# Will this change to a Trainium2 kernel pass its check?

The kernel runs 3 model parts in a row (w2v, aftf, olmo1) on the 8 cores of one Trainium2 chip. It is written with Tile and Bass and kept as a source tree under src/, which a build step joins into one file. The check builds it, runs it in the instruction-level simulator with the race detector on, and compares the outputs with a reference. The source before the change passes.

## The change

~~~diff
--- a/src/aftf/plan.py
+++ b/src/aftf/plan.py
@@ -1,6 +1,5 @@
 from src.common import tables
 from src.common.base import BF16, KT, P
-from src.common.warm import warm
 from src.aftf import own
 from src.aftf.config import OWN, TOKENS, VECTORS
 from src.aftf.features import Features
@@ -44,17 +43,15 @@
         self.own.second_norm()
         self.env.links.gather_halves(land, self.own.h)
         self.shared = SharedMlp(self.env, self.own.space.over(), self.weights, land, self.env.cols["aftf_b_mup"])
-    def mlp(self, land, fold, sends):
+    def mlp(self, land, fold, rest):
         env, m = self.env, self.shared
         m.biases()
         fold.step(18)
-        first = m.up()
-        env.stream.more(3, first)
-        sends(first)
+        env.stream.more(3, m.up())
         fold.step(4)
         m.down()
         m.send(land)
-        warm(env, 2, 4.0)
+        rest()
         fold.step(20)
         y = env.hold.tile([P, KT, OWN], BF16, "y1")
         env.stream.more(1, m.add_up(land, self.own.z, y))
--- a/src/common/exchange.py
+++ b/src/common/exchange.py
@@ -46,14 +46,12 @@
         for arm in self.env.tc.SwitchCoreId([ENG.Pool], n=ARMS):
             if arm.logical % CORES == 0:
                 self.cc.wait_inc(sem, count * engines_into_first(arm), acquire=lands)
-    def store(self, pairs, sent=None, behind=None):
+    def store(self, out, land, sent, behind=None):
         env = self.env
         for arm in env.tc.SwitchCoreId([ENG.Pool], n=ARMS):
             if arm.logical % CORES == 0:
-                if sent:
-                    self.cc.wait_inc(sent[0], sent[1] * engines_into_first(arm), acquire=[land for _, land in pairs])
-                for out, land in pairs:
-                    wait_for(env, env.nc.gpsimd.dma_start(out, land), behind)
+                self.cc.wait_inc(sent[0], sent[1] * engines_into_first(arm), acquire=[land])
+                wait_for(env, env.nc.gpsimd.dma_start(out, land), behind)
 @contextmanager
 def session(env, lands, sems):
     with env.tc.collective(replica_groups=ALL, shared_outs=lands.all(), sems=sems) as cc:
--- a/src/common/lands.py
+++ b/src/common/lands.py
@@ -2,25 +2,24 @@
 def halves(space, name):
     return [space.tile([P, CORES, KT // 2, 64], BF16, f"{name}{i}") for i in range(2)]
 class FirstLands:
-    def __init__(self, env):
+    def __init__(self, env, y0):
         space = env.arena.space("lands")
         self.mix = space.tile([P, CORES, 160], BF16, "land_mix")
         self.h1 = space.tile([P, CORES, KT, 64], BF16, "land_h1")
         self.mix1 = space.tile([P, CORES, 64], BF16, "land_mix1")
-        self.odd = env.nc.dram_tensor("land_odd", [512, D], BF16)[:, :]
+        self.y0 = y0
     def all(self):
-        return [*(t[:] for t in (self.mix, self.h1, self.mix1)), self.odd]
+        return [*(t[:] for t in (self.mix, self.h1, self.mix1)), self.y0]
 class SecondLands:
-    def __init__(self, env):
+    def __init__(self, env, y0):
         nc, space = env.nc, env.arena.space("lands")
         self.h2 = halves(space, "land_h2")
         self.share = [space.tile([P, CORES, KT // 2 * 64], BF16, f"land_part{i}") for i in range(2)]
         self.unit = halves(space, "land_unit")
         self.y2 = [t[:].rearrange("p r k t -> p r (k t)") for t in self.h2]
-        self.even = nc.dram_tensor("land_even", [512, D], BF16)[:, :]
-        self.tail = nc.dram_tensor("land_tail", [256, D], BF16)[:, :]
+        self.y0 = y0
         self.y1 = nc.dram_tensor("land_y1", [512, D], BF16)[:, :]
         self.res = nc.dram_tensor("land_res", [512, 256], BF16)[:, :]
     def all(self):
-        return [*(t[:] for t in (*self.h2, *self.unit, *self.share)), self.even, self.tail, self.y1, self.res]
+        return [*(t[:] for t in (*self.h2, *self.unit, *self.share)), self.y0, self.y1, self.res]
 
--- a/src/schedule.py
+++ b/src/schedule.py
@@ -1,7 +1,7 @@
 from contextlib import ExitStack
 from src.aftf.plan import Aftf
 from src.common.arena import SIDE, SLOTS, Arena
-from src.common.base import BF16, ENG, P
+from src.common.base import BF16, D, ENG, P
 from src.common.columns import Columns
 from src.common.consts import Consts
 from src.common.env import Env
@@ -25,7 +25,8 @@
     with ExitStack() as stack:
         env = begin(stack, tc, ins, outs)
         w2v, aftf, olmo1 = W2v(env), Aftf(env), Olmo1(env)
-        with session(env, FirstLands(env), 4) as lands:
+        y0 = env.nc.dram_tensor("land_y0", [1280, D], BF16)[:, :]
+        with session(env, FirstLands(env, y0), 4) as lands:
             side = env.arena.space("lands", skip=SIDE)
             w2v.attend(lands.mix, side, lambda: aftf.small_loads(side, olmo1_config.VECTORS))
             env.cols.turn(env, "rest")
@@ -37,22 +38,22 @@
             w2v.turn_next()
             aftf.near.turn()
             aftf.features.biases()
-            odd = w2v.send_next(lands.odd, aftf.keys())
+            odd_sent = w2v.send_next(y0, aftf.keys())
             aftf.mix(lands.mix1)
-            env.links.arrive(odd, [lands.odd])
+            env.links.arrive(odd_sent, [y0])
             w2v.fill(6)
             aftf.project(lands.mix1)
-            odd = lands.odd
-        with session(env, SecondLands(env), 12) as lands:
+        with session(env, SecondLands(env, y0), 12) as lands:
             fold = olmo1.start_fold(aftf.own.space)
             aftf.second_norm(lands.h2)
-            w2v.finish()
-            y1 = aftf.mlp(lands.share, fold, lambda up: w2v.send_rest(lands, up))
+            w2v.fill(8)
+            y1 = aftf.mlp(lands.share, fold, w2v.finish)
             olmo1.enter(y1, lands.unit)
             first = olmo1.hidden(lands.unit)
+            rest_sent = w2v.send_rest(y0, first)
             y1_sent = olmo1.send_rows(lands, first)
             last = olmo1.first_half()
-            w2v.store(odd, lands, last)
-            env.links.store([(outs[1][:, :], lands.y1)], y1_sent, behind=last)
+            env.links.store(outs[0][:, :], y0, rest_sent, behind=last)
+            env.links.store(outs[1][:, :], lands.y1, y1_sent, behind=last)
             olmo1.second_half(lands)
 
--- a/src/w2v/output.py
+++ b/src/w2v/output.py
@@ -1,4 +1,4 @@
-from src.common.base import ALU, CORES
+from src.common.base import ALU
 from src.common.rows import to_rows
 from src.w2v.config import EVEN, HEAD_ROWS, NEXT, ODD, REST, TAIL
 def add_up(env, acc, z, y, cols):
@@ -7,11 +7,12 @@
     return to_rows(env, space, 2, y[:, :, NEXT], ODD, "y0_odd")
 def turn_rest(env, space, y):
     return to_rows(env, space, 6, y[:, :, TAIL : REST.stop], EVEN, "y0_even"), to_rows(env, space, 7, y[:, :, 0:TAIL], TAIL, "y0_tail")
-def send(env, pairs, behind):
-    blocks = [(land.rearrange("(r t) d -> r t d", r=CORES), rows) for land, rows in pairs]
-    return env.links.to_first([(lambda r, b=b: b[r], rows[:]) for b, rows in blocks], behind)
-def store(env, odd, lands, sent, behind):
-    heads = env.outs[0][0:HEAD_ROWS, :].rearrange("(n two) d -> two n d", two=2)
-    env.links.arrive(sent, [lands.even, lands.tail])
-    env.links.store([(heads[1], odd), (heads[0], lands.even), (env.outs[0][HEAD_ROWS:, :], lands.tail)], behind=behind)
+def _heads(land):
+    return land[0:HEAD_ROWS, :].rearrange("(r t two) d -> two r t d", two=2, t=EVEN)
+def send_next(env, rows, land, behind):
+    return env.links.to_first([(lambda r: _heads(land)[1, r], rows[:])], behind)
+def send_rest(env, rows, land, behind):
+    even, tail = rows
+    tails = land[HEAD_ROWS:, :].rearrange("(r t) d -> r t d", t=TAIL)
+    return env.links.to_first([(lambda r: _heads(land)[0, r], even[:]), (lambda r: tails[r], tail[:])], behind)
 
--- a/src/w2v/plan.py
+++ b/src/w2v/plan.py
@@ -54,9 +54,7 @@
     def turn_next(self):
         self.next_rows = output.turn_next(self.env, self.env.arena.space("work", skip=NEXT_BYTES_AT), self.y)
     def send_next(self, land, behind):
-        return output.send(self.env, [(land, self.next_rows)], behind)
-    def send_rest(self, lands, behind):
-        self.sent = output.send(self.env, list(zip((lands.even, lands.tail), self.rest_rows)), behind)
-    def store(self, odd, lands, behind):
-        output.store(self.env, odd, lands, self.sent, behind)
+        return output.send_next(self.env, self.next_rows, land, behind)
+    def send_rest(self, land, behind):
+        return output.send_rest(self.env, self.rest_rows, land, behind)
 
~~~

## Review

The change merges land_odd, land_even and land_tail into one DRAM tensor land_y0 shared by two sessions, and moves w2v.finish and send_rest later. Which session, semaphore and store logic does src/common/exchange.py hold at present?

~~~text
$ cat -n src/common/exchange.py | sed -n '1,75p'
1	from contextlib import contextmanager
2	from src.common.base import ALL, CORES, ENG
3	from src.common.order import wait_for
4	from src.common.routes import ARMS, engines_into_first, route_to_first
5	class Links:
6	    def __init__(self, env, cc):
7	        self.env, self.cc, self.free = env, cc, list(cc.sems)
8	    def gather(self, pairs, pattern, behind=None):
9	        self._send(pairs, dict(repeat=pattern), behind)
10	    def gather_halves(self, lands, h, senders=CORES):
11	        flat, n = [land[:].rearrange("p r k t -> p r (k t)") for land in lands], h.shape[1] * h.shape[2] // len(lands)
12	        own = h[:].rearrange("p k t -> p (k t)")
13	        pairs = [(land, own[:, i * n : (i + 1) * n]) for i, land in enumerate(flat)]
14	        if senders == CORES:
15	            for pair in pairs:
16	                self.gather([pair], "R p f -> S p R f")
17	            return
18	        sems = [self.free.pop(0) for _ in pairs]
19	        for arm in self.env.tc.SwitchCoreId([ENG.Pool], n=ARMS):
20	            for sem, (dst, src) in zip(sems, pairs):
21	                if arm.logical % CORES < senders:
22	                    inc = self.cc.remote_dma_broadcast_einops(dst, src, remote_sem=sem, repeat="R p f -> S p R f")
23	        for sem, (dst, _) in zip(sems, pairs):
24	            self.cc.wait_inc(sem, inc * senders // CORES, acquire=[dst])
25	    def scatter(self, pairs, pattern, behind=None):
26	        self._send(pairs, dict(rearrange=pattern), behind)
27	    def _send(self, pairs, how, behind=None):
28	        sem, total = self.free.pop(0), 0
29	        for dst, src in pairs:
30	            total += self.cc.remote_dma_broadcast_einops(dst, src, remote_sem=sem, **how)
31	            wait_for(self.env, self.cc.last_trigger, behind)
32	        self.cc.wait_inc(sem, total, acquire=[dst for dst, _ in pairs])
33	    def to_first(self, pairs, behind=None):
34	        env, sem = self.env, self.free.pop(0)
35	        for arm in env.tc.SwitchCoreId([ENG.Pool], n=ARMS):
36	            rank, first, mask = route_to_first(arm)
37	            for dst, src in pairs:
38	                if rank == 0 and dst(0) is not None:
39	                    wait_for(env, env.nc.gpsimd.dma_start(dst(0), src), behind)
40	                elif rank:
41	                    route = dict(pid=first.pnc, routing_id=first.rid, dma_engine_mask=mask)
42	                    wait_for(env, self.cc.remote_dma(dst(rank), src, remote_sem=sem, **route), behind)
43	        return sem, len(pairs)
44	    def arrive(self, sent, lands):
45	        sem, count = sent
46	        for arm in self.env.tc.SwitchCoreId([ENG.Pool], n=ARMS):
47	            if arm.logical % CORES == 0:
48	                self.cc.wait_inc(sem, count * engines_into_first(arm), acquire=lands)
49	    def store(self, pairs, sent=None, behind=None):
50	        env = self.env
51	        for arm in env.tc.SwitchCoreId([ENG.Pool], n=ARMS):
52	            if arm.logical % CORES == 0:
53	                if sent:
54	                    self.cc.wait_inc(sent[0], sent[1] * engines_into_first(arm), acquire=[land for _, land in pairs])
55	                for out, land in pairs:
56	                    wait_for(env, env.nc.gpsimd.dma_start(out, land), behind)
57	@contextmanager
58	def session(env, lands, sems):
59	    with env.tc.collective(replica_groups=ALL, shared_outs=lands.all(), sems=sems) as cc:
60	        env.links = Links(env, cc)
61	        yield lands
~~~

Lines 33-56 of src/common/exchange.py showed that to_first uses a plain dma_start on rank 0 and remote_dma elsewhere, and that arrive, and store when sent is given, wait with acquire on the land. In which order does src/schedule.py call the sends, waits and stores across the two sessions?

~~~text
$ cat -n src/schedule.py | sed -n '1,60p'
1	from contextlib import ExitStack
2	from src.aftf.plan import Aftf
3	from src.common.arena import SIDE, SLOTS, Arena
4	from src.common.base import BF16, ENG, P
5	from src.common.columns import Columns
6	from src.common.consts import Consts
7	from src.common.env import Env
8	from src.common.exchange import session
9	from src.common.lands import FirstLands, SecondLands
10	from src.common.section import Counter
11	from src.common.stream import SLOT, Stream
12	from src.olmo1 import config as olmo1_config
13	from src.olmo1.plan import Olmo1
14	from src.w2v.plan import W2v
15	def begin(stack, tc, ins, outs):
16	    env = Env(tc, tc.nc, ins, outs)
17	    env.arena = Arena(stack, tc)
18	    env.hold = env.arena.space("hold")
19	    stack.enter_context(tc.manual_schedule(engines={ENG.PE, ENG.SP, ENG.Activation, ENG.DVE}))
20	    env.consts, env.cols = Consts(env), Columns()
21	    env.counters = {engine: Counter(env, engine) for engine in ("pe", "act", "dve")}
22	    env.stream = Stream(env, env.arena.space("ring").turns(SLOTS, [P, SLOT], BF16, "slot"))
23	    return env
24	def run(tc, ins, outs):
25	    with ExitStack() as stack:
26	        env = begin(stack, tc, ins, outs)
27	        w2v, aftf, olmo1 = W2v(env), Aftf(env), Olmo1(env)
28	        with session(env, FirstLands(env), 4) as lands:
29	            side = env.arena.space("lands", skip=SIDE)
30	            w2v.attend(lands.mix, side, lambda: aftf.small_loads(side, olmo1_config.VECTORS))
31	            env.cols.turn(env, "rest")
32	            aftf.near.exponentials()
33	            w2v.project(lands.mix)
34	            w2v.mlp()
35	            aftf.enter(w2v.next_tokens(), w2v.space.over(), lands.h1)
36	            w2v.fill(8)
37	            w2v.turn_next()
38	            aftf.near.turn()
39	            aftf.features.biases()
40	            odd = w2v.send_next(lands.odd, aftf.keys())
41	            aftf.mix(lands.mix1)
42	            env.links.arrive(odd, [lands.odd])
43	            w2v.fill(6)
44	            aftf.project(lands.mix1)
45	            odd = lands.odd
46	        with session(env, SecondLands(env), 12) as lands:
47	            fold = olmo1.start_fold(aftf.own.space)
48	            aftf.second_norm(lands.h2)
49	            w2v.finish()
50	            y1 = aftf.mlp(lands.share, fold, lambda up: w2v.send_rest(lands, up))
51	            olmo1.enter(y1, lands.unit)
52	            first = olmo1.hidden(lands.unit)
53	            y1_sent = olmo1.send_rows(lands, first)
54	            last = olmo1.first_half()
55	            w2v.store(odd, lands, last)
56	            env.links.store([(outs[1][:, :], lands.y1)], y1_sent, behind=last)
57	            olmo1.second_half(lands)
~~~

Lines 28-57 of src/schedule.py gave the order: send_next and arrive in the first session; finish, mlp with send_rest, then store in the second. Which methods of src/w2v/plan.py hold the fills, finish, the rest rows and their space?

~~~text
$ cat -n src/w2v/plan.py | sed -n '1,62p'
1	from src.common.base import BF16, F32, KT, P
2	from src.common.mlp import Pass
3	from src.common.project import Accumulators
4	from src.aftf.config import W2V_BYTES
5	from src.w2v import output, own
6	from src.w2v.attend import attend
7	from src.w2v.config import FULL, NEXT, NEXT_BYTES_AT, OWN, REST, REST_BYTES, VECTORS
8	from src.w2v.loads import Weights, loads
9	BLOCKS = 8
10	ACC_BANKS = (5, 6, 7)
11	class W2v:
12	    def __init__(self, env):
13	        self.env, self.weights = env, Weights(env.stream.plan(loads(env.ins)))
14	        self.y = env.hold.tile([P, KT, OWN], BF16, "y0")
15	    def attend(self, land, side, more_loads):
16	        env = self.env
17	        def small_loads():
18	            env.cols.load(env, env.hold, 6, "w2v", VECTORS, env.nc.sync)
19	            more_loads()
20	            self.rows = own.load_rows(env, side)
21	        attend(env, small_loads, land)
22	        env.cols.turn(env, "w2v")
23	    def project(self, land):
24	        env, self.space = self.env, self.env.arena.space("work")
25	        self.z = self.space.tile([P, KT, OWN], F32, "w2v_z")
26	        self.h = self.space.tile([P, KT, OWN], BF16, "w2v_h2")
27	        self.hids = [self.space.sub(1024) for _ in range(2)]
28	        scratch = self.space.over()
29	        assert scratch.at - env.arena.base["work"] == W2V_BYTES
30	        zb = scratch.tile([P, KT, OWN], BF16, "w2v_zb")
31	        res = own.residual(env, scratch, *self.rows)
32	        own.out_project(env, self.weights.w_o, land, res, self.z, zb)
33	        self.hids.insert(0, scratch.sub(1536))
34	        own.norm(env, scratch, self.z, zb, self.h)
35	    def mlp(self):
36	        env, b_up = self.env, (self.env.cols.tiles["w2v"], self.env.cols["w2v_b_up"])
37	        self.acc = Accumulators(env, ACC_BANKS, OWN, "w2v_acc")
38	        def part(js, cols, banks, i, release):
39	            return Pass(env, self.weights.mlp, self.h, b_up, self.acc, banks, self.hids[i], js, cols, release)
40	        part(range(0, FULL), slice(0, OWN), (0, 1, 2), 0, True).run()
41	        own.add_bias(env, self.z)
42	        part(range(FULL, BLOCKS), NEXT, (0, 1, 2), 1, False).run()
43	        env.stream.pause()
44	        self.rest = part(range(FULL, BLOCKS), REST, (0, 1), 2, True)
45	        output.add_up(env, self.acc, self.z, self.y, NEXT)
46	    def next_tokens(self):
47	        return self.y[:, :, NEXT]
48	    def fill(self, count):
49	        self.rest.step(count)
50	    def finish(self):
51	        self.rest.run()
52	        output.add_up(self.env, self.acc, self.z, self.y, REST)
53	        self.rest_rows = output.turn_rest(self.env, self.env.arena.space("work", size=REST_BYTES), self.y)
54	    def turn_next(self):
55	        self.next_rows = output.turn_next(self.env, self.env.arena.space("work", skip=NEXT_BYTES_AT), self.y)
56	    def send_next(self, land, behind):
57	        return output.send(self.env, [(land, self.next_rows)], behind)
58	    def send_rest(self, lands, behind):
59	        self.sent = output.send(self.env, list(zip((lands.even, lands.tail), self.rest_rows)), behind)
60	    def store(self, odd, lands, behind):
61	        output.store(self.env, odd, lands, self.sent, behind)
~~~

Lines 10, 37-39 and 44-55 of src/w2v/plan.py showed that the rest pass uses banks 0, 1 and the accumulators 5-7, and that finish opens the work region again with REST_BYTES. Hazards named: shared work bytes, shared PSUM banks, land_y0 across sessions. The lines left open how far finish moves past the AFTF work in program order. Which steps, banks and spaces does src/aftf/plan.py use in second_norm and in mlp, where the change puts finish as rest()?

~~~text
$ cat -n src/aftf/plan.py | sed -n '1,70p'
1	from src.common import tables
2	from src.common.base import BF16, KT, P
3	from src.common.warm import warm
4	from src.aftf import own
5	from src.aftf.config import OWN, TOKENS, VECTORS
6	from src.aftf.features import Features
7	from src.aftf.loads import Weights, loads
8	from src.aftf.mlp import SharedMlp
9	from src.aftf.near import Near
10	class Aftf:
11	    def __init__(self, env):
12	        self.env, self.weights = env, Weights(env.stream.plan(loads(env.ins)))
13	    def small_loads(self, side, more_vectors):
14	        env = self.env
15	        env.cols.load(env, env.hold, 7, "rest", VECTORS + more_vectors, env.nc.sync)
16	        self.near = Near(env, side)
17	    def enter(self, x, space, land):
18	        env, self.x, self.space = self.env, x, space
19	        load = tables.switch(env, tables.LOGEXP)
20	        norm = own.first_norm(env, space, x)
21	        h = space.tile([P, KT, OWN], BF16, "aftf_h")
22	        self.mixed = space.tile([P, TOKENS], BF16, "aftf_mix")
23	        norm.mean()
24	        norm.variance(load, then=tables.GELU)
25	        own.gather_norm(env, norm, h, land)
26	        self.features = Features(env, space.over(), self.weights, land, self.near.turned)
27	    def keys(self):
28	        self.features.keys()
29	        self.env.stream.more(2, self.features.first)
30	        return self.features.first
31	    def mix(self, land):
32	        f = self.features
33	        f.values()
34	        f.turn_keys()
35	        f.denominator()
36	        f.gates()
37	        f.turn_values()
38	        f.mix(self.mixed[:])
39	        self.env.links.scatter([(land[:], self.mixed[:])], "R p (S a) -> S p R a")
40	    def project(self, land):
41	        self.own = own.Own(self.env, self.space.over(), self.x, self.weights.w_o, land)
42	        self.env.stream.more(2, self.own.project())
43	    def second_norm(self, land):
44	        self.own.second_norm()
45	        self.env.links.gather_halves(land, self.own.h)
46	        self.shared = SharedMlp(self.env, self.own.space.over(), self.weights, land, self.env.cols["aftf_b_mup"])
47	    def mlp(self, land, fold, sends):
48	        env, m = self.env, self.shared
49	        m.biases()
50	        fold.step(18)
51	        first = m.up()
52	        env.stream.more(3, first)
53	        sends(first)
54	        fold.step(4)
55	        m.down()
56	        m.send(land)
57	        warm(env, 2, 4.0)
58	        fold.step(20)
59	        y = env.hold.tile([P, KT, OWN], BF16, "y1")
60	        env.stream.more(1, m.add_up(land, self.own.z, y))
61	        return y
~~~

With finish formerly ahead of aftf.mlp (src/schedule.py line 49), lines 49-56 of src/aftf/plan.py showed m.biases, fold.step(18), m.up, fold.step(4), m.down and m.send between its former place and the new one, where rest() replaces warm. At which step does src/common/mlp.py take and release its up banks and hidden tiles, so that 22 steps can be compared with the whole pass?

~~~text
$ cat -n src/common/mlp.py | sed -n '1,80p'
1	from src.common.base import ACT, BF16, F32, KT, P
2	from src.common.section import free, section, wait
3	from src.common.stream import row_tiles
4	HID = 4096
5	BLOCK = 512
6	TILES = BLOCK // P
7	HID_TILES = HID // P
8	def mlp_loads(w_up, w_down):
9	    up, down, loads = row_tiles(w_up), row_tiles(w_down), []
10	    for j in range(HID // BLOCK):
11	        loads.append(up[:, :, j * BLOCK : (j + 1) * BLOCK])
12	        loads.append(down[:, j * TILES : (j + 1) * TILES, :])
13	    return loads
14	class Pass:
15	    LEAD = 2
16	    def __init__(self, env, blocks, h, b_up, acc, banks, space, js=range(HID // BLOCK), cols=slice(None), release=True):
17	        n = cols.stop - cols.start
18	        self.env, self.blocks, self.h, self.b_up, self.acc, self.cols, self.release = env, blocks, h, b_up, acc, cols, release
19	        self.tiles, self.at = [j * TILES + i for j in js for i in range(TILES)], 0
20	        name = f"mlp{cols.start}_{self.tiles[0]}"
21	        self.new_ups = lambda: [env.arena.bank(b, [P, n], F32, f"{name}_up{b}") for b in banks]
22	        self.hids = [space.tile([P, n], BF16, f"{name}_hid{i}") for i in range(self.LEAD + 2)]
23	        self.pe, self.act = env.counters["pe"], env.counters["act"]
24	    def left(self):
25	        return len(self.tiles) + self.LEAD - self.at
26	    def run(self):
27	        self.step(self.left())
28	    def step(self, count):
29	        steps, over = range(self.at, self.at + min(count, self.left())), []
30	        self.at += len(steps)
31	        self.gelu_at, self.touched, self.gelus = {}, [], []
32	        self.ups = self.new_ups()
33	        with section(self.env, "mlp", self.pe, self.act) as done:
34	            for n in steps:
35	                if n < len(self.tiles):
36	                    self._up(n)
37	                if n >= self.LEAD:
38	                    over += self._down(done, n - self.LEAD)
39	            free(done, self.pe, [t for t in self.touched if not any(t is b.slot for b in over)])
40	            free(done, self.act, self.gelus)
41	        for block in over:
42	            block.done()
43	    def _up(self, n):
44	        nc, t, ps, hid = self.env.nc, self.tiles[n], self.ups[n % len(self.ups)], self.hids[n % len(self.hids)]
45	        (j, i), act = divmod(t, TILES), self.h[:, :, self.cols]
46	        self.touched += [self.blocks[2 * j].slot, self.h, ps]
47	        self.gelus += [ps, hid, self.b_up[0]]
48	        wait(nc.tensor, self.act, self.gelu_at.get(n - len(self.ups)))
49	        for k in range(KT):
50	            w = self.blocks[2 * j].view[:, k, i * P : (i + 1) * P]
51	            last = nc.tensor.matmul(ps[:], w, act[:, k, :], start=k == 0, stop=k == KT - 1)
52	        wait(nc.scalar, self.pe, self.pe.up(last))
53	        self.gelu_at[n] = self.act.up(nc.scalar.activation(hid[:], ps[:], ACT.Gelu_apprx_tanh, bias=self.b_up[1][:, t : t + 1]))
54	    def _down(self, done, n):
55	        nc, t, hid = self.env.nc, self.tiles[n], self.hids[n % len(self.hids)]
56	        j, i = divmod(t, TILES)
57	        self.touched += [self.blocks[2 * j + 1].slot, hid, *self.acc.held]
58	        wait(nc.tensor, self.act, self.gelu_at.get(n))
59	        for m in range(KT):
60	            start = t == 0 and self.acc.opens_bank(m)
61	            w = self.blocks[2 * j + 1].view[:, i, m * P : (m + 1) * P]
62	            last = nc.tensor.matmul(self.acc[m][:, self.cols], w, hid[:], start=start, stop=t == HID_TILES - 1, skip_group_check=True)
63	        self.pe.up(last)
64	        if not (self.release and i == TILES - 1):
65	            return []
66	        pair = self.blocks[2 * j : 2 * j + 2]
67	        free(done, self.pe, [b.slot for b in pair if any(t is b.slot for t in self.touched)])
68	        return pair
~~~

src/common/mlp.py lines 39-40 showed free calls per section, and line 32 showed that step takes new up tiles each time. Which tiles does the shared MLP of src/aftf/mlp.py place, when are ups and hid freed, and do the up and down parts meet the rest pass?

~~~text
$ cat -n src/aftf/mlp.py | sed -n '1,75p'
1	from src.common.base import ACT, ALU, BF16, CORES, F32, KT, P
2	from src.common.norm import bias_through
3	from src.common.section import free, section, wait
4	from src.aftf.config import HID_TILES, OWN, TOKENS, W2V_BYTES
5	class SharedMlp:
6	    def __init__(self, env, space, weights, h, b_up):
7	        self.env, self.weights, self.h, self.b_up = env, weights, h, b_up
8	        self.hid = space.tile([P, HID_TILES, TOKENS], BF16, "aftf_hid")
9	        work = env.arena.space("work", skip=W2V_BYTES)
10	        self.parts = [work.tile([P, CORES, KT // 2, OWN], BF16, f"aftf_part{i}") for i in range(2)]
11	        self.ups = [env.arena.bank(i, [P, TOKENS], F32, f"aftf_up_ps{i}") for i in range(HID_TILES)]
12	    def biases(self):
13	        env, up = self.env, self.weights.up.view
14	        shift = env.hold.tile([P, KT], BF16, "aftf_shift_m")
15	        env.nc.vector.tensor_copy(shift[:], env.cols["aftf_b_m"])
16	        self.bias = env.hold.tile([P, HID_TILES], F32, "aftf_up_bias")
17	        bias_through(env, 4, lambda i, k: up[:, k, i * P : (i + 1) * P], shift, self.b_up, self.bias[:], "aftf_up_bias")
18	    def up(self):
19	        nc, up, first = self.env.nc, self.weights.up.view, None
20	        for half in range(2):
21	            for i, ps in enumerate(self.ups):
22	                for k in range(half * KT // 2, (half + 1) * KT // 2):
23	                    act = self.h[half][:, :, k % (KT // 2), :]
24	                    mm = nc.tensor.matmul(ps[:], up[:, k, i * P : (i + 1) * P], act, start=k == 0, stop=k == KT - 1, skip_group_check=True)
25	                    first = first or mm
26	                if half:
27	                    nc.scalar.activation(self.hid[:, i, :], ps[:], ACT.Gelu_apprx_tanh, bias=self.bias[:, i : i + 1])
28	        self.weights.up.done()
29	        return first
30	    def down(self):
31	        env, nc, weights = self.env, self.env.nc, self.weights.down
32	        pe, act = env.counters["pe"], env.counters["act"]
33	        banks = [env.arena.bank(b, [P, TOKENS], F32, f"aftf_down_ps{b}") for b in range(HID_TILES)]
34	        emptied = {}
35	        with section(env, "aftf_down", pe, act) as done:
36	            for m in range(KT):
37	                ps, (half, at) = banks[m % len(banks)], divmod(m, KT // 2)
38	                wait(nc.tensor, act, emptied.get(m - len(banks)))
39	                for i in range(HID_TILES):
40	                    w = weights.view[:, i, m * P : (m + 1) * P]
41	                    last = nc.tensor.matmul(ps[:], w, self.hid[:, i, :], start=i == 0, stop=i == HID_TILES - 1)
42	                wait(nc.scalar, pe, pe.up(last))
43	                copy = nc.scalar.copy(self.parts[half][:, :, at, :], ps[:].rearrange("p (s t) -> p s t", t=OWN))
44	                emptied[m] = act.up(copy)
45	                if at == KT // 2 - 1:
46	                    free(done, act, [self.parts[half]])
47	            free(done, pe, [self.hid, weights.slot, *banks])
48	            free(done, act, banks)
49	        weights.done()
50	    def send(self, lands):
51	        flat = "p s m t -> p s (m t)"
52	        self.env.links.scatter([(land[:], part[:].rearrange(flat)) for land, part in zip(lands, self.parts)], "R p S a -> S p R a")
53	    def add_up(self, lands, z, y):
54	        nc, ps, first = self.env.nc, self.env.arena.bank(4, [P, 2, KT // 2 * OWN], F32, "aftf_sum_ps"), None
55	        for half, land in enumerate(lands):
56	            for r in range(CORES):
57	                mm = nc.tensor.matmul(ps[:, half], self.env.consts.identity[:], land[:, r, :], start=r == 0, stop=r == CORES - 1)
58	                first = first or mm
59	        nc.vector.tensor_tensor(y[:].rearrange("p m t -> p (m t)"), ps[:].rearrange("p h c -> p (h c)"), z[:].rearrange("p m t -> p (m t)"), ALU.add)
60	        return first
~~~

Line 9 of src/aftf/mlp.py opens the work region at W2V_BYTES, so the parts of the shared MLP begin where the scratch of W2V began. The values behind the names in W2V are still open. What are the lines of src/w2v/config.py, with REST_BYTES, NEXT_BYTES_AT, HEAD_ROWS, EVEN, ODD, TAIL, REST and NEXT?

~~~text
$ grep -rnE = src/w2v/config.py
2:TOKENS = 1280
3:TILES = TOKENS // P
4:SEG = 640
5:SEGS = TOKENS // SEG
6:SEG_TILES = SEG // P
7:E = 64
8:HEADS = 2
9:SCALE = 0.125
10:EPS = 1e-5
11:CHUNKS = (((0, 2), (2, 5)), ((0, 3), (3, 5)))
12:HALF = SEG // 2
13:TAIL, EVEN, ODD = 32, 64, 64
14:OWN = TAIL + EVEN + ODD
15:REST = slice(0, TAIL + EVEN)
16:NEXT = slice(TAIL + EVEN, OWN)
17:HEAD_ROWS = 1024
18:REST_BYTES = 2 * 2048
19:NEXT_BYTES_AT = 34 * 1024
20:FULL = 2
21:VECTORS = ["w2v_b_o", "w2v_g_m", "w2v_b_m", "w2v_b_up", "w2v_b_down"]
~~~

W2V bytes: z, h and two sub spaces end at W2V_BYTES, asserted in src/w2v/plan.py line 29; the parts of the shared MLP start there. Lines 11 and 33 of src/aftf/mlp.py take the banks from 0 on, where the rest pass has banks 0 and 1, and use HID_TILES for the number of up and down banks, still unknown in number. What values do the names in src/aftf/config.py have?

~~~text
$ grep -rnE = src/aftf/config.py
2:TOKENS = 512
3:TILES = TOKENS // P
4:OWN = 64
5:EPS = 1e-5
6:HID_TILES = 4
7:W2V_BYTES = 9728
8:VECTORS = ["aftf_g_a", "aftf_b_a", "aftf_b_k", "aftf_b_v", "aftf_b_q", "aftf_b_o", "aftf_g_m", "aftf_b_m", "aftf_b_mup", "aftf_b_mdown"]
~~~

The banks are worked: AFTF has 0-4 until finish, the accumulators 5-7. The schedule lists land_y0 as a shared output of two sessions, where lines 58-61 of src/common/exchange.py pass the lands to tc.collective. Where does the library define tc.collective itself, remote_dma and wait_inc?

~~~text
$ grep -rnE 'def (remote_dma|wait_inc|collective|_enter_collective|tile_collective)\b|class \w*Collective\w*|shared_outs:' lib/concourse
(library or docs, not printed)
~~~

Which pages under docs/ speak of shared outputs, sessions or acquire?

~~~text
$ grep -rnE 'shared_outs|acquire|collective\(' docs
(library or docs, not printed)
~~~

lib/concourse/tile.py holds TileCollectiveContext at line 603 and wait_inc at 727. Does a wait_inc on one session's semaphore cover bytes that another session's semaphore announced?

~~~text
$ cat -n lib/concourse/tile.py | sed -n '686,765p'
(library or docs, not printed)
~~~

Open: m.up writes the tiles of src/aftf/mlp.py line 11 in banks 0 and 1 after fill(8), whose GELU of steps 20 and 21 may still read. What does the Tile page say of overlapping tiles?

~~~text
$ grep -rnE 'overlap|alias|same (bytes|memory|place|offset)|offset=|older tile|release|live' docs/trainium-docs/programming-models/02-tile.md
(library or docs, not printed)
~~~

For tiles placed by hand with offset=, line 48 of the Tile page says that the first write to one waits for the last uses of those written before it on the same bytes. That covers banks 0-3 between fill(8), up, down and finish. No fired hazard was found in the lines read; the OLMO code stays unread. Does the changed kernel pass?

## Verdict

1. The change gives y0 one DRAM land, splits the rest pass into fill(8) and a late finish, and sends its rows after hidden.
2. Rows: odd row 2(64r+t)+1 and even row 2(64r+t) equal the former store's mapping; tails keep 1024+32r+t. Counts follow pairs and engines (exchange.py 43 and 48), not shapes.
3. Land across sessions: the wait for the odd rows is announced in the first session; the store acquires the whole land with rest_sent.
4. Banks: the accumulators keep 5-7 longer. In between come biases (4), up and down (0-3). Bank 0 and 1 tiles of fill(8) may still be read by GELU when up starts, but for tiles placed with offset= the first write to one waits for the last uses of those written before it on the same bytes.
5. Work region: z, h and the sub space of the rest hidden tiles end at 9728, where the parts start. Rest rows lie at 0-4096.
6. Weightiest: step 4, ordered. Open: the OLMO code was not read.

Forecast: passes.

## The check

~~~text
tile_stack_w2v_aftf_olmo1.py: 44 modules, 1538 lines
Relative error of output 0 in the simulator: 3.455e-03
Relative error of output 1 in the simulator: 4.429e-03
Relative error of output 2 in the simulator: 5.473e-03
1 passed
~~~

## What the pass rests on

The run passed all three outputs, so step 4 of the trace held without a failure. Safety now rests on AFTF's down banks 0-3 (src/aftf/mlp.py line 33) staying clear of ACC_BANKS 5-7 (src/w2v/plan.py line 10), live until the late finish. Does Tile order the kernel when down takes banks 4-7?

The change lets the W2V accumulators in banks 5-7 live across m.down, since rest() runs finish after it. Line 33 of src/aftf/mlp.py keeps the down tiles in banks 0-3. With banks 4-7, the first write of a down tile in banks 5-7 would have to wait for the last use of an accumulator, which is in finish; finish's matmuls stand behind down on PE, whose order is manual. That is a cycle, likely refused by Tile's scheduler. With finish ahead of mlp, as before the change, those banks would likely be free.

~~~diff
--- a/src/aftf/mlp.py
+++ b/src/aftf/mlp.py
@@ -30,7 +30,7 @@
     def down(self):
         env, nc, weights = self.env, self.env.nc, self.weights.down
         pe, act = env.counters["pe"], env.counters["act"]
-        banks = [env.arena.bank(b, [P, TOKENS], F32, f"aftf_down_ps{b}") for b in range(HID_TILES)]
+        banks = [env.arena.bank(4 + b, [P, TOKENS], F32, f"aftf_down_ps{b}") for b in range(HID_TILES)]
         emptied = {}
         with section(env, "aftf_down", pe, act) as done:
             for m in range(KT):
~~~

Deadlock at the build: Tile's scheduler likely reports the aftf_down section or tile slots aftf_down_ps1 to aftf_down_ps3 waiting for w2v_acc tiles whose remaining matmuls in finish come later on PE. The simulator does not start.

~~~text
tile_stack_w2v_aftf_olmo1.py: 44 modules, 1538 lines
E   concourse.bass_interp.DeadlockException: Deadlock detected!
E   Tile aftf_down_ps1_3195 (needed by I-5895, InstRemoteWaitInc from src/common/section.py:14) is waiting for a slot of tag 'offset=10240 bytes=2048 bufs=1 align_bytes=32' of pool 'banks' (bufs=1); all of that tag's slots are held by w2v_acc0_1323.
E   If the tiles on a line above must be live at the same time, raise bufs= for their tag or give some of them another tag.
E   If tiles on the same bytes must be live at the same time, give one of them other bytes, for example with offset= or a larger ring window.
Core 0 deadlocked waiting for tile slot aftf_down_ps1_3195 (space=PSUM, bytes=262144, tag=Some("offset=10240 bytes=2048 bufs=1 align_bytes=32_banks_98")) in I-5895
(cores stuck: [0]; every core's waits and its program are in check.log)
1 failed
~~~

## Why

The change runs w2v.finish behind m.down (rest() in src/aftf/plan.py), so the W2V accumulators in banks 5-7 (ACC_BANKS, src/w2v/plan.py) stay in use across the AFTF down step. Line 33 of src/aftf/mlp.py puts the four down tiles in banks 0-3, clear of them, and the changed kernel passed. With those tiles in banks 4-7, Tile's scheduler stopped the build: aftf_down_ps1, at offset 10240 (bank 5), waited for a slot held by w2v_acc0, whose remaining matmuls are in finish, later in PE's manual order. That run bears out the bank clash; banks 4-7 were not tried with the earlier finish, and no run isolates land_y0 or the reuse of banks 0 and 1.

In these runs, down tiles in banks apart from the accumulators passed; down tiles overlapping them, with finish still to come, failed.

Read before the verdict: src/common/exchange.py:1-75, src/schedule.py:1-60, src/w2v/plan.py:1-62, src/aftf/plan.py:1-70, src/common/mlp.py:1-80, src/aftf/mlp.py:1-75, lib/concourse/tile.py:686-765.
